# Will this change to a Trainium2 kernel pass its check?

The kernel runs 3 model parts in a row (gemma1b, dsv2, olmo1) on the 8 cores of one Trainium2 chip. It is written with Tile and Bass and kept as a source tree under src/, which a build step joins into one file. The check builds it, runs it in the instruction-level simulator with the race detector on, and compares the outputs with a reference. The source before the change passes.

## The change

~~~diff
--- a/src/schedule.py
+++ b/src/schedule.py
@@ -42,8 +42,8 @@
     t = setup.place(nc, env.arena)
     with tc.manual_schedule():
         gemma_attention(env, g, d, t)
-        gemma_ffn(env, g, d)
-        dsv2_attention(env, d, g, o)
+        gemma_ffn(env, g, d, t)
+        dsv2_attention(env, d, g, o, t)
         dsv2_out(env, d, g, o)
         dsv2_ffn(env, d, o)
         tail(env, g, d, o, outs)
@@ -70,7 +70,6 @@
         stream.batch(*wo)
         lifts = g_layer.lift_loads(env, g)
         stream.run([load] for load in lifts[:2])
-        setup.load_rest(nc, env.ins, env.c, t)
         g_scores.run(env, g)
         g_mix.run(env, g)
         r.scatter(2, g.yhead0[:])
@@ -80,24 +79,25 @@
         stream.batch(lifts[2])
         r.gather(4, g.h20[:])
         r.gather(5, g.h21[:])
-        setup.fill_rest(nc, env.lanes, env.arena, env.c, t)
-def gemma_ffn(env, g, d):
+def gemma_ffn(env, g, d, t):
     stream = env.stream
     stream.gate(ahead=True)
     stream.run(g_layer.lower_loads(env, g))
     more = d_layer.attention_loads(env, d)
+    setup.load_rest(env.nc, env.ins, env.c, t)
     stream.batch(more["w_kv"])
     stream.batch(more["w_q"])
     d_ffn.prepare(env, d)
     g_ffn.first(env, g)
-def dsv2_attention(env, d, g, o):
+def dsv2_attention(env, d, g, o, t):
     nc, tc, stream = env.nc, env.tc, env.stream
     lifts = d_layer.lift_loads(env, d)
+    setup.fill_rest(nc, env.lanes, env.arena, env.c, t)
     with Round(tc, [g.sumsa0[:], g.sumsa1[:], d.hall0[:], d.hall1[:], d.latall[:]]) as r:
         r.scatter(0, g.parta0[:])
         r.scatter(1, g.parta1[:])
         d_layer.pack(env, d)
-        g_ffn.lift_piece(env, g, 0, 4)
+        g_ffn.lift_piece(env, g, 0, 3)
         nc.scalar.preload_act_table_set(LOG_EXP)
         g_fold.run(env, g, second=False)
         stream.gate()
@@ -109,7 +109,7 @@
         d_latent.run(env, d)
         r.gather(4, d.lat[:])
         nc.scalar.preload_act_table_set(GELU)
-        g_ffn.lift_piece(env, g, 4, 7)
+        g_ffn.lift_piece(env, g, 3, 7)
         d_keys.pack(env, d)
         d_queries.run(env, d)
         stream.gate()
~~~

## Review

The change moves load_rest and fill_rest later and shifts one piece of the Gemma lift. In src/schedule.py, what stands around the old place of load_rest?

~~~text
$ cat -n src/schedule.py | sed -n '1,80p'
1	import src.dsv2.attn_out as d_attn_out
2	import src.dsv2.entry as d_entry
3	import src.dsv2.ffn as d_ffn
4	import src.dsv2.fold as d_fold
5	import src.dsv2.keys as d_keys
6	import src.dsv2.latent as d_latent
7	import src.dsv2.layer as d_layer
8	import src.dsv2.mix as d_mix
9	import src.dsv2.output as d_output
10	import src.dsv2.plan as d_plan
11	import src.dsv2.queries as d_queries
12	import src.dsv2.scores as d_scores
13	import src.gemma1b.attn_out as g_attn_out
14	import src.gemma1b.entry as g_entry
15	import src.gemma1b.ffn as g_ffn
16	import src.gemma1b.fold as g_fold
17	import src.gemma1b.keys as g_keys
18	import src.gemma1b.layer as g_layer
19	import src.gemma1b.mix as g_mix
20	import src.gemma1b.output as g_output
21	import src.gemma1b.plan as g_plan
22	import src.gemma1b.queries as g_queries
23	import src.gemma1b.scores as g_scores
24	import src.olmo1.cache as o_cache
25	import src.olmo1.entry as o_entry
26	import src.olmo1.layer as o_layer
27	import src.olmo1.mix as o_mix
28	import src.olmo1.output as o_output
29	import src.olmo1.plan as o_plan
30	import src.olmo1.scores as o_scores
31	import src.olmo1.token as o_token
32	from src.common import setup
33	from src.common.consts import GELU, LOG_EXP, SILU
34	from src.common.env import Env
35	from src.common.exchange import Round, on_rank0
36	def run(tc, ins, outs, stack):
37	    nc = tc.nc
38	    env = Env(tc, ins, stack)
39	    g = env.arena.lay("gemma", g_plan.TABLE)
40	    d = env.arena.lay("dsv2", d_plan.TABLE)
41	    o = env.arena.lay("olmo", o_plan.TABLE)
42	    t = setup.place(nc, env.arena)
43	    with tc.manual_schedule():
44	        gemma_attention(env, g, d, t)
45	        gemma_ffn(env, g, d)
46	        dsv2_attention(env, d, g, o)
47	        dsv2_out(env, d, g, o)
48	        dsv2_ffn(env, d, o)
49	        tail(env, g, d, o, outs)
50	def gemma_attention(env, g, d, t):
51	    nc, tc, stream = env.nc, env.tc, env.stream
52	    nc.sync.dma_start(env.c.ident32[:], t.tables[:, 0:128])
53	    setup.load_first(nc, env.ins, env.c, t)
54	    pid = nc.sync.partition_id()
55	    g_entry.load(nc, env.ins, g, pid)
56	    setup.load_own(nc, env.ins, env.c, t, pid)
57	    *first, wo = g_layer.attention_loads(env, g)
58	    stream.run(first)
59	    with Round(tc, [g.hq[:], g.kvall[:], g.ysums0[:], g.ysums1[:], g.hall0[:], g.hall1[:]]) as r:
60	        g_entry.root(env, g)
61	        setup.fill_norm(nc, env.lanes, env.arena, env.c, t)
62	        g_entry.run(env, g)
63	        r.scatter(0, g.hmine[:])
64	        setup.fill_first(nc, env.lanes, env.arena, env.c, t)
65	        g_keys.run(env, g)
66	        r.gather(1, g.kvo[:])
67	        setup.mask(nc, env.lanes, env.c, t)
68	        g_queries.run(env, g)
69	        stream.gate()
70	        stream.batch(*wo)
71	        lifts = g_layer.lift_loads(env, g)
72	        stream.run([load] for load in lifts[:2])
73	        setup.load_rest(nc, env.ins, env.c, t)
74	        g_scores.run(env, g)
75	        g_mix.run(env, g)
76	        r.scatter(2, g.yhead0[:])
77	        r.scatter(3, g.yhead1[:])
78	        g_attn_out.run(env, g)
79	        stream.gate()
80	        stream.batch(lifts[2])
~~~

Lines 70 to 80 show load_rest at line 73 before g_scores.run, and the diff places it after g_layer.lower_loads. The schedule takes these calls, and setup.place, from src/common/setup. Which tiles does load_rest write, on which engines, and where does setup.place put the staging tiles of t?

~~~text
$ cat -n src/common/setup.py | sed -n '1,80p'
1	import numpy as np
2	from concourse import bass, mybir
3	from src.common.arena import BF16, F32, WEIGHT, half
4	from src.common.consts import ALU, FAR, GAINS, LATER, LOG_EXP, ROWS
5	from src.common import tables
6	I32 = mybir.dt.int32
7	AT = WEIGHT + 138496
8	TEMPS = {
9	    "grow": (AT, [128, 128], BF16),
10	    "grow0": (AT + 11520, [128, 128], BF16),
11	    "key1": (AT + 256, [128, 8, 48], I32),
12	    "late": (AT + 8448, [128, 2, 384], F32),
13	    "own": (AT + 3328, [128, 2, 128], BF16),
14	    "query": (AT + 7424, [128, 2, 2, 128], BF16),
15	    "turns": (AT + 3840, [128, 256], F32),
16	    "grow2": (AT + 4864, [128, 128], BF16),
17	    "key2": (AT + 5120, [128, 8, 32], I32),
18	    "cs2": (AT + 6144, [128, 2, 2, 32], BF16),
19	    "cs2r": (AT + 6400, [128, 2, 2, 4, 32], BF16),
20	}
21	def place(nc, arena):
22	    t = arena.lay("setup", TEMPS)
23	    t.tables = nc.inline_tensor(np.concatenate([tables.identity(), tables.quarter_turn(32), tables.quarter_turn(64)], axis=1), "tables32")
24	    t.where = nc.inline_tensor(tables.positions(), "positions32")
25	    return t
26	def load_first(nc, ins, c, t):
27	    nc.scalar.preload_act_table_set(LOG_EXP)
28	    nc.scalar.dma_start(t.grow0[:9, :], ins["gemma1b_g_a"].rearrange("(r d) -> r d", d=128))
29	    for name, (first, rows, _, _) in GAINS.items():
30	        if 0 < first < LATER:
31	            nc.scalar.dma_start(t.grow[first - 9 : first - 9 + rows, :], ins[name].rearrange("(r d) -> r d", d=128))
32	def load_own(nc, ins, c, t, pid):
33	    for i, name in enumerate(("cos", "sin")):
34	        mine = ins["gemma1b_" + name].rearrange("(j c) d -> c j d", c=8)[bass.ds(pid, 1), :, :]
35	        nc.sync.dma_start(t.own[:48, i, :], mine.rearrange("o j d -> (o j) d"))
36	        tiles = ins["gemma1b_" + name].rearrange("(s k p) d -> s p k d", s=2, p=96)
37	        nc.sync.dma_start(t.query[:96, i, :, :], tiles[bass.ds(pid % 2, 1), :, :, :].rearrange("o p k d -> (o p) k d"))
38	    nc.sync.dma_start(c.pos[:, 2:6], t.where[:, bass.ds(pid * 4 + 2, 4)])
39	    nc.gpsimd.iota(t.key1[:], [[1, 8], [8, 48]], base=0, channel_multiplier=0)
40	def load_rest(nc, ins, c, t):
41	    nc.sync.dma_start(t.turns[:], t.tables[:, 128:384])
42	    nc.sync.dma_start(c.pos[:, 0:2], t.where[:, 0:2])
43	    for name, (first, rows, _, _) in GAINS.items():
44	        if first >= LATER:
45	            at = first - LATER
46	            nc.sync.dma_start(t.grow2[at : at + rows, :], ins[name].rearrange("(r d) -> r d", d=128))
47	    for row, name in ((92 - LATER, "olmo1_cos"), (93 - LATER, "olmo1_sin")):
48	        twice = ins[name][:, :].unsqueeze(1).to_broadcast([1, 2, 64])
49	        nc.sync.dma_start(t.grow2[row : row + 1, :].rearrange("p (r d) -> p r d", r=2), twice)
50	    for i, name in enumerate(("cos", "sin")):
51	        nc.sync.dma_start(t.cs2[:, i, :, :], ins["dsv2_" + name].rearrange("(q p) d -> p q d", p=128))
52	def gains(nc, dve, c, got, first, last):
53	    for at, count, added, factor in [*GAINS.values(), (92, 2, 0.0, 1.0)]:
54	        if first <= at < last:
55	            dve.up(nc.vector.tensor_scalar(c.gain[:, at : at + count], got[:, at - first : at - first + count], added, factor, ALU.add, ALU.mult))
56	def fill_norm(nc, lanes, arena, c, t):
57	    bank = arena.banks[1]
58	    with lanes.section("setup.norm", [c.ident, c.gain, t.grow0, bank]) as s:
59	        rows = s.pe.up(nc.tensor.transpose(half(bank)[:, 0:9], t.grow0[:9, :], c.ident[:9, :9]))
60	        nc.vector.wait_ge(s.pe.sem, rows)
61	        gains(nc, s.dve, c, half(bank), 0, 9)
62	def fill_first(nc, lanes, arena, c, t):
63	    b = arena.banks
64	    uses = [c.ident, c.gain, c.cos1, c.sin1, c.cosq, c.sinq, t.grow, t.own, t.query, b[0], b[2]]
65	    with lanes.section("setup", uses) as s:
66	        pe, act, dve = s.pe, s.act, s.dve
67	        count = LATER - 9
68	        rows = pe.up(nc.tensor.transpose(half(b[0])[:, 0:count], t.grow[:count, :], c.ident[:count, :count]))
69	        for i in range(2):
70	            last = nc.tensor.transpose(half(b[2])[:, 64 * i : 64 * i + 48], t.own[:48, i, :], c.ident[:48, :48])
71	            for k in range(2):
72	                at = 128 + 192 * i + 96 * k
73	                last = nc.tensor.transpose(half(b[2])[:, at : at + 96], t.query[:96, i, k, :], c.ident[:96, :96])
74	        own = pe.up(last)
75	        nc.scalar.wait_ge(pe.sem, own)
76	        nc.scalar.copy(c.cos1[:], half(b[2])[:, 0:48])
77	        nc.scalar.copy(c.sin1[:], half(b[2])[:, 64:112])
78	        nc.scalar.copy(c.cosq[:], half(b[2])[:, 128:320])
79	        act.up(nc.scalar.copy(c.sinq[:], half(b[2])[:, 320:512]))
80	        nc.vector.wait_ge(pe.sem, rows)
~~~

Lines 7 to 20 place the staging tiles from AT = WEIGHT + 138496; load_rest fills turns, grow2, cs2 and c.pos[:, 0:2], all on the sync queue. What does fill_rest read and write, and does mask read key2 or the pos columns?

~~~text
$ cat -n src/common/setup.py | sed -n '80,150p'
80	        nc.vector.wait_ge(pe.sem, rows)
81	        gains(nc, dve, c, half(b[0]), 9, LATER)
82	def mask(nc, lanes, c, t):
83	    with lanes.section("setup.mask", [c.mask1, c.pos, t.key1, t.late]) as s:
84	        dve = s.dve
85	        key = t.key1[:].rearrange("p c j -> p (c j)")
86	        for g in range(2):
87	            late = dve.up(nc.vector.tensor_scalar(t.late[:, g, :], key, c.pos[:, 2 + 2 * g : 3 + 2 * g], None, ALU.is_gt))
88	            nc.vector.wait_ge(dve.sem, late)
89	            out = dve.up(nc.vector.scalar_tensor_tensor(t.late[:, g, :], key, c.pos[:, 3 + 2 * g : 4 + 2 * g], t.late[:, g, :], ALU.is_le, ALU.add))
90	            nc.vector.wait_ge(dve.sem, out)
91	            dve.up(nc.vector.tensor_scalar(c.mask1[:, g, :], t.late[:, g, :], FAR, None, ALU.mult))
92	def fill_rest(nc, lanes, arena, c, t):
93	    b = arena.banks
94	    uses = [c.ident, c.ones32, c.turn32, c.turn64, c.gain, c.mask2, c.cos2, c.sin2, c.pos, t.turns, t.grow2, t.key2, t.cs2, t.cs2r, b[1], b[3]]
95	    with lanes.section("setup2", uses) as s:
96	        pe, act, dve, pool = s.pe, s.act, s.dve, s.pool
97	        keys = pool.up(nc.gpsimd.iota(t.key2[:], [[1, 8], [8, 32]], base=0, channel_multiplier=0))
98	        nc.vector.memset(c.ones32[:], 1.0)
99	        for i in range(2):
100	            wide = dve.up(nc.vector.tensor_copy(t.cs2r[:, i, :, :, :], t.cs2[:, i, :, :].unsqueeze(2).to_broadcast([128, 2, 4, 32])))
101	        dve.up(nc.vector.tensor_copy(c.turn32[:], t.turns[:, 0:128]))
102	        dve.up(nc.vector.tensor_copy(c.turn64[:], t.turns[:, 128:256]))
103	        more = ROWS - LATER
104	        rows = pe.up(nc.tensor.transpose(half(b[1])[:, 0:more], t.grow2[:more, :], c.ident[:more, :more]))
105	        nc.tensor.wait_ge(dve.sem, wide)
106	        for i in range(2):
107	            for q in range(2):
108	                last = nc.tensor.transpose(half(b[3])[:, 256 * i + 128 * q : 256 * i + 128 * q + 128], t.cs2r[:, i, q, :, :].rearrange("p r d -> p (r d)"), c.ident[:, :])
109	        second = pe.up(last)
110	        nc.scalar.wait_ge(pe.sem, second)
111	        nc.scalar.copy(c.cos2[:], half(b[3])[:, 0:256])
112	        act.up(nc.scalar.copy(c.sin2[:], half(b[3])[:, 256:512]))
113	        nc.vector.wait_ge(pe.sem, rows)
114	        gains(nc, dve, c, half(b[1]), LATER, ROWS)
115	        nc.vector.wait_ge(pool.sem, keys)
116	        for q in range(2):
117	            dve.up(nc.vector.tensor_scalar(c.mask2[:, q, :], t.key2[:].rearrange("p c j -> p (c j)"), c.pos[:, q : q + 1], FAR, ALU.is_gt, ALU.mult))
~~~

The rest tiles fill W + 142336 to W + 145920 from the offsets in setup.py lines 15 to 19: 138496 + 3840 for turns, and 138496 + 6400 + 1024 for the end of cs2r. Which tiles of the DeepSeek plan share those bytes?

~~~text
$ cat -n src/dsv2/plan.py | sed -n '1,80p'
1	from src.common.arena import BF16, F32, WEIGHT as W, WORK as A
2	TABLE = {
3	    "wkv": (W + 69312, [128, 16, 576], BF16),
4	    "wq": (W + 87744, [128, 16, 384], BF16),
5	    "wqr": (W + 100032, [128, 16, 128], BF16),
6	    "lift": (W + 104128, [128, 4, 512], BF16),
7	    "wo": (W + 108224, [128, 2, 2048], BF16),
8	    "gate": (W + 116416, [128, 11040], BF16),
9	    "up": (W, [128, 11040], BF16),
10	    "down": (W + 22080, [128, 6, 2048], BF16),
11	    "wkr": (A + 25152, [128, 16, 128], BF16),
12	    "hall0": (W + 138496, [128, 8, 8, 32], BF16),
13	    "hall1": (W + 142592, [128, 8, 8, 32], BF16),
14	    "xg": (A + 13280, [128, 16, 32], F32),
15	    "sq": (A + 15328, [128, 16, 32], BF16),
16	    "lv": (A + 13280, [128, 4, 256], BF16),
17	    "h0": (A + 16352, [128, 8, 32], BF16),
18	    "h1": (A + 16864, [128, 8, 32], BF16),
19	    "rs": (A + 17376, [128, 32], F32),
20	    "lat": (A + 17504, [128, 5, 32], BF16),
21	    "latg": (A + 17824, [128, 4, 32], F32),
22	    "lsq": (A + 18336, [128, 4, 32], BF16),
23	    "lrs": (A + 18592, [128, 32], F32),
24	    "mix": (A + 18720, [128, 2, 256], BF16),
25	    "latall": (A + 29920, [128, 8, 5, 32], BF16),
26	    "q": (A + 32480, [128, 3, 256], BF16),
27	    "kn": (A + 34016, [128, 2, 256], BF16),
28	    "kr": (A + 35040, [128, 2, 256], BF16),
29	    "v": (A + 36064, [128, 2, 256], BF16),
30	    "t": (A + 47008, [128, 2, 256], F32),
31	    "sm": (W + 146688, [128, 4, 256], F32),
32	    "st": (A + 53888, [128, 16], F32),
33	    "p": (W + 138496, [128, 4, 256], BF16),
34	    "inv": (W + 140544, [128, 2, 256], F32),
35	    "pt": (W + 144640, [128, 2, 2, 256], BF16),
36	    "part0": (A + 37088, [128, 8, 8, 32], BF16),
37	    "part1": (A + 41184, [128, 8, 8, 32], BF16),
38	    "sums0": (A + 22848, [128, 8, 8, 32], BF16),
39	    "sums1": (A + 26944, [128, 8, 8, 32], BF16),
40	    "x1": (A + 32480, [128, 16, 32], F32),
41	    "hall20": (A + 3328, [128, 8, 8, 32], BF16),
42	    "hall21": (A + 7424, [128, 8, 8, 32], BF16),
43	    "ha0": (A + 17504, [128, 8, 48], BF16),
44	    "ha1": (A + 18272, [128, 8, 48], BF16),
45	    "hb": (A + 37088, [128, 16, 208], BF16),
46	    "act": (A + 34560, [128, 3, 208], F32),
47	    "hida": (A + 19744, [128, 6, 48], BF16),
48	    "hidb": (A, [128, 6, 208], BF16),
49	    "parta": (A + 23232, [128, 8, 16, 6], BF16),
50	    "sumsa": (A + 24768, [128, 8, 16, 6], BF16),
51	    "partb0": (A + 37920, [128, 8, 8, 26], BF16),
52	    "partb1": (A + 41248, [128, 8, 8, 26], BF16),
53	    "sumsb0": (A + 44576, [128, 8, 8, 26], BF16),
54	    "sumsb1": (A + 47904, [128, 8, 8, 26], BF16),
55	    "y1t": (A + 51232, [128, 16, 32], BF16),
56	    "nat0": (A + 23232, [128, 1024], BF16),
57	    "nat1": (A + 20736, [128, 1024], BF16),
58	}
~~~

d.hall0 and d.hall1 (W + 138496 to W + 146688) cover the staging bytes. lanes.section receives a list of uses, among them c.pos and the staging tiles. Where in src/ is section defined?

~~~text
$ grep -rnE 'def section|class |\.tick\(|Lanes\(|def lift_piece|def first|def prepare|def pack|lift_piece\(|\.gate\(' src
src/gemma1b/queries.py:13:                    env.stream.tick()
src/gemma1b/ffn.py:22:def first(env, m):
src/gemma1b/ffn.py:28:def lift_piece(env, m, first, last):
src/gemma1b/attn_out.py:15:                    env.stream.tick()
src/schedule.py:69:        stream.gate()
src/schedule.py:79:        stream.gate()
src/schedule.py:86:    stream.gate(ahead=True)
src/schedule.py:100:        g_ffn.lift_piece(env, g, 0, 4)
src/schedule.py:103:        stream.gate()
src/schedule.py:112:        g_ffn.lift_piece(env, g, 4, 7)
src/schedule.py:115:        stream.gate()
src/schedule.py:135:    env.stream.gate()
src/schedule.py:139:    d_ffn.lift_piece(env, d, 0, 1)
src/schedule.py:147:        d_ffn.lift_piece(env, d, 1, 3)
src/schedule.py:151:        stream.gate()
src/schedule.py:164:            d_ffn.lift_piece(env, d, tile, tile + 1)
src/common/arena.py:5:class Arena:
src/common/stream.py:1:class Stream:
src/common/order.py:2:class Line:
src/common/order.py:9:class Section:
src/common/order.py:29:class Lanes:
src/common/order.py:34:    def section(self, name, uses):
src/common/env.py:5:class Env:
src/common/env.py:10:        self.lanes, self.stream = Lanes(tc), Stream(tc)
src/common/exchange.py:4:class Round:
src/dsv2/queries.py:18:                    env.stream.tick()
src/dsv2/layer.py:8:def pack(env, m):
src/dsv2/fold.py:12:def first(env, m):
src/dsv2/ffn.py:5:def prepare(env, m):
src/dsv2/ffn.py:8:def prepare_lower(env, m):
src/dsv2/ffn.py:37:def pack(env, m):
src/dsv2/ffn.py:42:def pack_more(env, m):
src/dsv2/ffn.py:48:def lift_piece(env, m, first, last):
src/dsv2/keys.py:3:def pack(env, m):
src/build.py:43:class Module:
src/build.py:112:            self.edit(n.lineno, line.index(n.name.encode(), line.index(b"class " if isinstance(n, ast.ClassDef) else b"def ", n.col_offset) + 4), n.name, self.prefix + n.name)
~~~

The earlier listing did not show how Round protects its receiving tiles d.hall0 and d.hall1 against peers. In exchange.py, how does a Round open its collective over these tiles?

~~~text
$ cat -n src/common/exchange.py | sed -n '1,80p'
1	from concourse import mybir
2	from concourse.libnrt import get_dma_mask_from_physical, logical_to_physical_core_id, PhysicalAddress
3	CHIP = [list(range(8))]
4	class Round:
5	    def __init__(self, tc, into):
6	        self.tc, self.into = tc, into
7	    def __enter__(self):
8	        self.ctx = self.tc.collective(replica_groups=CHIP, shared_outs=self.into, sems=len(self.into))
9	        self.cc = self.ctx.__enter__()
10	        return self
11	    def __exit__(self, *exc):
12	        return self.ctx.__exit__(*exc)
13	    def _send(self, i, mine, **how):
14	        count = self.cc.remote_dma_broadcast_einops(self.into[i], mine, remote_sem=self.cc.sems[i], **how)
15	        self.cc.wait_inc(self.cc.sems[i], count, acquire=[self.into[i]])
16	    def gather(self, i, mine, pattern="R p n t -> S p R n t"):
17	        self._send(i, mine, repeat=pattern)
18	    def scatter(self, i, mine, pattern="R p S n t -> S p R n t"):
19	        self._send(i, mine, rearrange=pattern)
20	    def to_rank0(self, i, mine, place):
21	        tc, cc, every = self.tc, self.cc, self.into[i]
22	        tc.nc.sync.dma_start(place(0), mine)
23	        for arm in tc.SwitchCoreId(engines=[mybir.EngineType.Pool], n=128):
24	            rank = arm.logical % 8
25	            if rank:
26	                pid, rid, mask = _route(arm, 0)
27	                cc.remote_dma(place(rank), mine, remote_sem=cc.sems[i], pid=pid, routing_id=rid, dma_engine_mask=mask)
28	            else:
29	                phys = [logical_to_physical_core_id(arm.logical + r, arm.node_id_4) for r in range(8)]
30	                total = sum(get_dma_mask_from_physical(p, phys[0]).bit_count() for p in phys[1:])
31	                cc.wait_inc(cc.sems[i], total, acquire=[every])
32	def _route(arm, rank):
33	    phys = logical_to_physical_core_id(arm.logical - arm.logical % 8 + rank, arm.node_id_4)
34	    to = PhysicalAddress.from_phys(phys, node_id=arm.node_id_4)
35	    return to.pnc, to.rid, get_dma_mask_from_physical(int(arm) % 128, phys)
36	def on_rank0(tc, body):
37	    for arm in tc.SwitchCoreId(engines=[mybir.EngineType.SP], n=128):
38	        if arm.logical % 8 == 0:
39	            body()
~~~

g_ffn.first now precedes fill_rest, and lift_piece is cut at 3 instead of 4. In src/gemma1b/ffn.py, which banks and tiles do first and lift_piece use?

~~~text
$ cat -n src/gemma1b/ffn.py | sed -n '1,80p'
1	from src.common import ffn
2	from src.common.consts import ACT
3	from src.gemma1b.config import FIRST, HIDDEN_TILES, OWN, SPLIT, TILES
4	TILES_ROWS = [(i, rows) for i, (_, rows) in enumerate(HIDDEN_TILES)]
5	AT = [at for at, _ in HIDDEN_TILES]
6	ROWS = [rows for _, rows in HIDDEN_TILES]
7	def _lift(nc, s, m, banks, tiles, hid, a, z, split=0, tick=None):
8	    return ffn.lift(
9	        nc, s, banks, tiles, TILES,
10	        lambda i, k: m.gate[:, k, AT[i] : AT[i] + ROWS[i]],
11	        lambda i, k: m.up[:, k, AT[i] : AT[i] + ROWS[i]],
12	        lambda k: m.hall0[:, :, k, a:z] if k < SPLIT else m.hall1[:, :, k - SPLIT, a:z],
13	        ACT.Gelu_apprx_tanh, lambda i: m.act[:, i, :], lambda i: hid[: ROWS[i], i, :], 8 * (z - a), split, tick,
14	    )
15	def _lower(nc, s, m, banks, outs, hid, out, ready, columns, halves=None):
16	    ffn.lower(
17	        nc, s, banks, outs, len(ROWS),
18	        lambda n, k: m.down[: ROWS[k], k, 128 * n : 128 * n + 128],
19	        lambda k: hid[: ROWS[k], k, :], ready,
20	        out, columns, lambda bank: bank.rearrange("p (c t) -> p c t", c=8), halves,
21	    )
22	def first(env, m):
23	    nc, b = env.nc, env.banks
24	    with env.lanes.section("gemma.ffn", [m.hall0, m.hall1, m.gate, m.up, m.down, m.act, m.hida, m.parta0, m.parta1, *b[:7]]) as s:
25	        ready = _lift(nc, s, m, b[0:6], TILES_ROWS, m.hida, 0, FIRST, SPLIT, env.stream.tick)
26	        out = ffn.in_halves(SPLIT, m.parta0, m.parta1)
27	        _lower(nc, s, m, b[3:7], range(TILES), m.hida, out, ready, 8 * FIRST, (SPLIT, m.parta0, m.parta1))
28	def lift_piece(env, m, first, last):
29	    nc, lanes, b = env.nc, env.lanes, env.banks
30	    with lanes.section("gemma.lift", [m.hall0, m.hall1, m.gate, m.up, m.act, m.hidb, *b[: min(3, last - first)]]) as s:
31	        _lift(nc, s, m, b[0:3], TILES_ROWS[first:last], m.hidb, FIRST, OWN)
32	def lower_piece(env, m, first, last):
33	    nc, lanes, b = env.nc, env.lanes, env.banks
34	    with lanes.section("gemma.lower", [m.hidb, m.down, m.partb, *b[3 : 3 + min(3, last - first)]]) as s:
35	        _lower(nc, s, m, b[3:6], range(first, last), m.hidb, lambda n: m.partb[:, :, n, :], (), 8 * (OWN - FIRST))
~~~

Lines 22 to 27 of src/gemma1b/ffn.py show that first lifts with banks 0 to 5 and lowers with banks 3 to 6. Section is defined in src/common/order.py. What do a section's entry and exit hand to tile_critical, and under which counts are its uses released?

~~~text
$ cat -n src/common/order.py | sed -n '1,60p'
1	ENGINES = ("pe", "act", "dve", "pool")
2	class Line:
3	    def __init__(self, sem):
4	        self.sem, self.n = sem, 0
5	    def up(self, ins):
6	        ins.then_inc(self.sem, 1)
7	        self.n += 1
8	        return self.n
9	class Section:
10	    def __init__(self, tc, name, sems, uses):
11	        self.tc, self.name, self.uses, self.done = tc, name, list(uses), {}
12	        self.lines = {e: Line(sems[e]) for e in ENGINES}
13	        self.early = set()
14	    def __enter__(self):
15	        self.pe, self.act, self.dve, self.pool = (self.lines[e] for e in ENGINES)
16	        self.ctx = self.tc.tile_critical(name=self.name, done=self.done)
17	        self.ctx.__enter__()
18	        return self
19	    def free(self, line, count, *tensors):
20	        self.done.setdefault((line.sem, count), []).extend(t[:] for t in tensors)
21	        self.early |= {id(t) for t in tensors}
22	    def __exit__(self, *exc):
23	        if exc[0] is None:
24	            last = [t[:] for t in self.uses if id(t) not in self.early]
25	            for line in self.lines.values():
26	                if line.n:
27	                    self.done.setdefault((line.sem, line.n), []).extend(last)
28	        return self.ctx.__exit__(*exc)
29	class Lanes:
30	    RING = 4
31	    def __init__(self, tc):
32	        self.tc, self.turn = tc, 0
33	        self.sets = [{e: tc.alloc_semaphore(f"lane_{e}{i}") for e in ENGINES} for i in range(self.RING)]
34	    def section(self, name, uses):
35	        sems = self.sets[self.turn % self.RING]
36	        self.turn += 1
37	        return Section(self.tc, name, sems, uses)
~~~

order.py lines 29 to 37 rotate four semaphore sets over the sections, so gemma.ffn and setup2 swap sets in the changed order. Which pages under docs/ cover tile_critical, reuse of its semaphores, shared_outs, and overlapping fixed addresses?

~~~text
$ grep -rnE 'tile_critical|shared_outs|done=|alloc_sbuf_tensor_at|overlap' docs
(library or docs, not printed)
~~~

The search pointed to docs/trainium-docs/programming-models/02-tile.md lines 118 to 160, which cover section entry waits, done counts and aliases. What exactly does the page say about section edges and shared semaphores?

~~~text
$ cat -n docs/trainium-docs/programming-models/02-tile.md | sed -n '116,180p'
(library or docs, not printed)
~~~

02-tile.md lines 145 to 160 say that Tile orders aliases at section edges and adds entry counts. Where in lib/concourse/tile.py are shared_outs and the handshake treated?

~~~text
$ grep -rnE 'shared_outs|replica_group_handshake\(|synchronizes=' lib/concourse/tile.py
(library or docs, not printed)
~~~

The grep pointed to lib/concourse/tile.py lines 2429 to 2528, where shared_outs is consumed. What do those lines make the entry signal wait for?

~~~text
$ cat -n lib/concourse/tile.py | sed -n '2425,2504p'
(library or docs, not printed)
~~~

tile.py lines 2482 to 2488 pass shared_aps, which include shared_outs, as release of the first ready signal, when siblings is unset; so the signal is tied to earlier users of d.hall0 and d.hall1. Among what is left unread are the inside of Tile's Rust scheduler and src/olmo1/plan.py. The question for the check: does the later staging stay ordered before peers' writes, and does the build accept the order?

## Verdict

1. The change issues load_rest on sync behind lower_loads, runs setup2 after g_ffn.first, and cuts the lift at tile 3.
2. Bytes: staging spans W+142336 (138496+3840) to W+145920 (138496+6400+1024), under d.hall0 and d.hall1, which peers write. This weighs most. Before, setup2 preceded g_ffn.first; now it immediately precedes the Round. setup2 lists the staging tiles under its final counts (order.py 22-27), 02-tile.md line 154 orders aliases, and the ready signal releases shared_outs (tile.py 2487). Closed, if Tile's unread Rust code follows that page. d.gate ends at W+138496. The olmo plan was unread, but gemma_ffn receives no o.
3. Early reads: g_ffn.first reads no constants. mask reads pos columns 2 to 5.
4. Banks 1 and 3: gemma.ffn, setup2 and gemma.lift list their banks, so Tile orders them.
5. Semaphore sets swap, but counts are section-relative (02-tile.md lines 147, 157).
6. Lift: three banks both ways. It likely passes.

Forecast: passes.

## The check

~~~text
tile_stack_gemma1b_dsv2_olmo1.py: 49 modules, 1642 lines
Relative error of output 0 in the simulator: 5.003e-03
Relative error of output 1 in the simulator: 6.582e-03
Relative error of output 2 in the simulator: 7.500e-03
1 passed
~~~

## What the pass rests on

The check passed, with relative errors of the three outputs from about 5e-3 to 7.5e-3. Where in lib/concourse/bass_interp.py does the race detector come in?

~~~text
$ grep -rnE 'RaceCondition|race_detect|vector_clock|happens.before|def .*race' lib/concourse/bass_interp.py
(library or docs, not printed)
~~~

Which lines under docs/ describe the race detector?

~~~text
$ grep -rnE 'race detector|RaceCondition|SemaphoreRace' docs
(library or docs, not printed)
~~~

The scatters of g.parta0 and g.parta1 precede d_entry.run in schedule.py, and peers' sends of d.h0 follow it. In src/dsv2/entry.py, which inputs does d_entry.run take, so that a core's setup2 could be ordered before the peers' writes by data alone?

~~~text
$ cat -n src/dsv2/entry.py | sed -n '1,40p'
1	from src.common import norms
2	from src.common.consts import ALU, gain
3	from src.dsv2.config import GEMMA_TILES as G, OWN, SPLIT, TILES
4	def run(env, m):
5	    nc, lanes, c, b = env.nc, env.lanes, env.c, env.banks
6	    with lanes.section("dsv2.entry", [c.y0t, m.sq, m.xg, m.rs, m.h0, m.h1, c.ones, c.gain, c.eps, b[7]]) as s:
7	        pe, act, dve = s.pe, s.act, s.dve
8	        g = gain(c, "dsv2_g_a")
9	        x = c.y0t[:, :, :OWN]
10	        sq = act.up(norms.squares(nc, m.sq[:, :G, :], x))
11	        dve.up(nc.vector.tensor_tensor(m.xg[:, :G, :], x, norms.over_tokens(g[:, :G], OWN), ALU.mult))
12	        xg = dve.up(nc.vector.tensor_tensor(m.xg[:, G:, :], x[:, : TILES - G, :], norms.over_tokens(g[:, G:], OWN), ALU.mult))
13	        nc.tensor.wait_ge(act.sem, sq)
14	        total = pe.up(norms.total(nc, c.ones, b[7][:, :OWN], lambda k: m.sq[:, k % G, :], TILES))
15	        root = norms.root(nc, s, m.rs[:], b[7][:, :OWN], c.eps[:, 2:3], (pe, total))
16	        nc.vector.wait_ge(act.sem, root)
17	        nc.vector.wait_ge(dve.sem, xg)
18	        for i, out in enumerate((m.h0, m.h1)):
19	            mine = m.xg[:, SPLIT * i : SPLIT * i + SPLIT, :]
20	            s.free(dve, dve.up(nc.vector.tensor_tensor(out[:], mine, norms.over_tiles(m.rs[:], SPLIT), ALU.mult)), out)
~~~

dsv2/entry.py lines 6 to 20 show that d.h0 and d.h1 need c.gain on the sending core, while nothing there reads another core's setup2. The try moves setup2 behind the ready signal and both scatters: do peers' writes into d.hall0 and d.hall1 then race with its staging accesses?

The rest tiles lie in the bytes of d.hall0 and d.hall1. fill_rest stands ahead of the Round, so the ready signal, which releases the shared_outs, waits for setup2's last use of those bytes. With fill_rest behind the two scatters, the signal leaves first. A peer's send of d.h0 or d.h1 needs this core's g.parta0 and g.parta1, not its setup2, so the peer's write is unordered with the staging reads and writes here. The race detector should stop the run with a RaceCondition.

~~~diff
--- a/src/schedule.py
+++ b/src/schedule.py
@@ -92,10 +92,10 @@
 def dsv2_attention(env, d, g, o, t):
     nc, tc, stream = env.nc, env.tc, env.stream
     lifts = d_layer.lift_loads(env, d)
-    setup.fill_rest(nc, env.lanes, env.arena, env.c, t)
     with Round(tc, [g.sumsa0[:], g.sumsa1[:], d.hall0[:], d.hall1[:], d.latall[:]]) as r:
         r.scatter(0, g.parta0[:])
         r.scatter(1, g.parta1[:])
+        setup.fill_rest(nc, env.lanes, env.arena, env.c, t)
         d_layer.pack(env, d)
         g_ffn.lift_piece(env, g, 0, 3)
         nc.scalar.preload_act_table_set(LOG_EXP)
~~~

The build should accept the order. The run likely ends in a data race, a RaceCondition between a remote write into d.hall0 or d.hall1 and an access of setup2 to t.turns, t.grow2, t.key2, t.cs2 or t.cs2r.

~~~text
tile_stack_gemma1b_dsv2_olmo1.py: 49 modules, 1642 lines
E   concourse.bass_interp.WorkerRaceCondition: Worker process crashed during simulation: 1 (exit code 1), 2 (exit code 1), 3 (exit code 1), 4 (exit code 1), 6 (exit code 1), 7 (exit code 1), 8 (exit code 1)
E   Worker 1 raised bass_rust.RaceCondition: Multi-core race on timed_kernel/dsv2_hall1_177: prior op issued by core 0, current op issued by core 2 (detected on core 0)
E   WRITE(timed_kernel/dsv2_hall1_177) without proper synchronization with prior op READ(timed_kernel/setup_key2_265) which is core 0 DVE instruction #83, but this WRITE is only synchronized with core 0 DVE instructions through #71.
E   Prior Instruction I-1048 : DVE TensorScalarPtr out=[dt.bfloat16@timed_kernel/const_mask2_101_set+256:[[512, 128], [1, 256]]] in=[dt.int32@timed_kernel/setup_key2_265_set:[[256, 128], [1, 256]], dt.float32@timed_kernel/const_pos_104_set+1:[[6, 128], [1, 1]], -1000000000000000000000000000000] op0=AluOpType.is_gt reverse0=False op1=AluOpType.mult reverse1=False apply_transpose=False is_tensor_scalar_addr=False is_scalar_tensor_tensor=False is_tensor_tensor_scan=False negate_second_output=False  update:S[lane_dve3]++1 layer=timed_kernel
E   Current Instruction I-1218 :  PL RemoteDMABroadcastHostgenTriggerAnt wait:S[DMAHOSTGEN0_88]>=48 out=[dt.bfloat16@timed_kernel/dsv2_hall1_177_set:[[2048, 128], [1, 2048]]] in=[dt.bfloat16@timed_kernel/dsv2_h1_182_set:[[256, 128], [1, 256]]] contiguous_bytes=512 remote_sem=127 remote_sem_name=collective_1_88 local_sem_update=SyncUpdate(sync_type='semaphore', id=148, ant_name='DMAHOSTGEN3_88', update_mode='sem-add-imm', update_value=16, update_reg=None) src_stride_d=0 src_stride_i=262144 src_stride_j=0 dst_stride_s=512 dst_stride_i=262144 dst_stride_j=0 dim_i=128 dim_j=1 dst_shared=False cce=0 cce_dtype=0 replica_group_size=8 port_peer_only=False  layer=timed_kernel
E   Prior READ AP: PhysicalAccessPattern(ap=[[256, 128], [1, 256]], offset=0, dtype=dt.int32, dynamic_ap_info=None, memref='timed_kernel/setup_key2_265', memsetref='timed_kernel/setup_key2_265_set', shape_register=None, bass_ap=None)
E   Current WRITE AP: PhysicalAccessPattern(ap=[[2048, 128], [1, 256]], offset=512, dtype=dt.bfloat16, dynamic_ap_info=None, memref='timed_kernel/dsv2_hall1_177', memsetref='timed_kernel/dsv2_hall1_177_set', shape_register=None, bass_ap=None)
E   Shadow view of prior READ:730
E   Shadow view of current WRITE:927
E   Prior Instruction Traceback:
E     File "test_sim_stack_gemma1b_dsv2_olmo1.py", line 1161, in test_tile_stack_gemma1b_dsv2_olmo1
E       _rtest()
E     File "test_sim_stack_gemma1b_dsv2_olmo1.py", line 867, in test_tile_stack_gemma1b_dsv2_olmo1
E       _ret = tile_stack_gemma1b_dsv2_olmo1_kernel(tc, ins, outs)
E     File "src/main.py:17, in tile_stack_gemma1b_dsv2_olmo1_kernel
E       schedule__run(tc, {name: ap for name, ap in ins.items()}, outs, stack)
E     File "src/schedule.py:46, in schedule__run
E       schedule__dsv2_attention(env, d, g, o, t)
E     File "src/schedule.py:98, in schedule__dsv2_attention
E       common_setup__fill_rest(nc, env.lanes, env.arena, env.c, t)
E     File "src/common/setup.py:117, in common_setup__fill_rest
E       dve.up(nc.vector.tensor_scalar(c.mask2[:, q, :], t.key2[:].rearrange("p c j -> p (c j)"), c.pos[:, q : q + 1], common_consts__FAR, common_consts__ALU.is_gt, common_consts__ALU.mult))
E   Current Instruction Traceback:
E     File "test_sim_stack_gemma1b_dsv2_olmo1.py", line 1161, in test_tile_stack_gemma1b_dsv2_olmo1
E       _rtest()
E     File "test_sim_stack_gemma1b_dsv2_olmo1.py", line 867, in test_tile_stack_gemma1b_dsv2_olmo1
E       _ret = tile_stack_gemma1b_dsv2_olmo1_kernel(tc, ins, outs)
E     File "src/main.py:17, in tile_stack_gemma1b_dsv2_olmo1_kernel
E       schedule__run(tc, {name: ap for name, ap in ins.items()}, outs, stack)
E     File "src/schedule.py:46, in schedule__run
E       schedule__dsv2_attention(env, d, g, o, t)
E     File "src/schedule.py:108, in schedule__dsv2_attention
E       r.gather(3, d.h1[:])
E     File "src/common/exchange.py:17, in gather
E       self._send(i, mine, repeat=pattern)
E     File "src/common/exchange.py:14, in _send
E       count = self.cc.remote_dma_broadcast_einops(self.into[i], mine, remote_sem=self.cc.sems[i], **how)
E     File "concourse/tile.py", line 989, in remote_dma_broadcast_einops
E     File "concourse/bass.py", line 830, in remote_dma_broadcast_einops
E   (The other workers' errors are in this exception's `raised`, and on stderr.)
1 failed
~~~

## Why

In src/common/setup.py, t.turns, t.grow2, t.key2, t.cs2 and t.cs2r lie in bytes that d.hall0 and d.hall1 of src/dsv2/plan.py also occupy. In the changed src/schedule.py, fill_rest stands ahead of the Round that lists both halls in shared_outs; lib/concourse/tile.py gives these to the first ready signal as release when siblings is unset. That version passed. With fill_rest behind both scatters, a RaceCondition named core 2's write to dsv2_hall1 and core 0's DVE read of setup_key2: the read was DVE instruction 83, the write synchronized with core 0's DVE only through 71. The move crossed the Round's opening and both scatters together, so the runs do not isolate the signal's wait. Carry away: here, fill_rest ahead of the Round that shares d.hall0 and d.hall1 held, and fill_rest behind that Round's first two scatters raced.

Read before the verdict: src/schedule.py:1-80, src/common/setup.py:1-80, src/common/setup.py:80-150, src/dsv2/plan.py:1-80, src/common/exchange.py:1-80, src/gemma1b/ffn.py:1-80, src/common/order.py:1-60, docs/trainium-docs/programming-models/02-tile.md:116-180, lib/concourse/tile.py:2425-2504.
